# Will this change to a Trainium2 kernel pass its check?

The kernel runs 3 model parts in a row (commandr, nemotron, minicpmd) on the 8 cores of one Trainium2 chip. It is written with Tile and Bass and kept as a source tree under src/, which a build step joins into one file. The check builds it, runs it in the instruction-level simulator with the race detector on, and compares the outputs with a reference. The source before the change passes.

## The change

~~~diff
--- a/src/commandr/plan.py
+++ b/src/commandr/plan.py
@@ -22,8 +22,8 @@
     "c_mixT": (3072, "c_ff0", "n_att"),
     "c_hidT": (5376, "c_ff0", "n_att"),
     "c_part": (2048, "c_out0", "n_att", 5),
-    "c_xown": (1024, "c_ff0", "n_gap", 3),
-    "c_d": (1024, "c_out0", "n_gap", 3),
+    "c_xown": (1024, "c_ff0", "n_gap2", 3),
+    "c_d": (1024, "c_out0", "n_gap2", 3),
     "c_land": (2048, "c_ff6", "hand", 6),
     "y0": (1024, "c_out0", "end", 3),
 }
--- a/src/common/rows.py
+++ b/src/common/rows.py
@@ -38,14 +38,14 @@
         out.append((xh[0:n], n))
     return out
 def flip_rows(pg, out, rows):
-    nc, f, at, place, moves = pg.nc, pg.bank("r_flip", [P, 1024], BF), 0, 0, []
+    nc, place, moves = pg.nc, 0, []
     for x, n in rows:
-        chunks, each = x.shape[1], n // 8
+        f, chunks, each = pg.bank("r_flip", [P, 1024], BF), x.shape[1], n // 8
         for c in range(chunks):
-            nc.tensor.transpose(out=f[:, at + n * c : at + n * (c + 1)], in_=x[:, c, :], identity=pg.const["ident"][0:n, 0:n])
-        src = f[:, at : at + n * chunks].rearrange("p (c i q) -> p c q i", c=chunks, q=8)
+            nc.tensor.transpose(out=f[:, n * c : n * (c + 1)], in_=x[:, c, :], identity=pg.const["ident"][0:n, 0:n])
+        src = f[:, 0 : n * chunks].rearrange("p (c i q) -> p c q i", c=chunks, q=8)
         moves.append((out[:, :, place : place + each].rearrange("p (c q) i -> p c q i", q=8), src))
-        at, place = at + n * chunks, place + each
+        place += each
     for copy, (dst, src) in zip((nc.vector.tensor_copy, nc.scalar.copy), moves):
         copy(out=dst, in_=src)
 
--- a/src/common/tokens.py
+++ b/src/common/tokens.py
@@ -10,12 +10,6 @@
             for token in range(first + r * each, first + (r + 1) * each):
                 table[r, token % P, token // P] = 1.0
     return table
-def pick_table():
-    table = np.zeros((CORES, 8, 32), np.float32)
-    for r in range(CORES):
-        for i in range(8):
-            table[r, i, 8 * (i % 4) + r] = 1.0
-    return table
 def load_table(pg, name, table):
     from_core = pg.nc.inline_tensor(table, name=name)
     out = pg.sb(name, list(table.shape[1:]), F32)
--- a/src/minicpmd/latents.py
+++ b/src/minicpmd/latents.py
@@ -5,21 +5,20 @@
     rows = pg.kept["m_rot"] = pg.sb("m_rot", [P, ST, MINE, R])
     src = pg.ins["minicpmd_rot_past"]
     pg.stream.fill("m_rot", rows, [(rows[:, :, b, :], src[b].rearrange("(p s) c -> p s c", p=P)) for b in range(MINE)])
-def flip_pair(pg, pair, busy=0):
+def flip_pair(pg, pair):
     nc, ident, latT = pg.nc, pg.const["ident"][:], pg.sb(f"m_latT{pair}", [P, 2, 2, ST * P])
     pg.kept["m_latT", pair] = latT
     for i in range(2):
         (lat,) = pg.stream.take(f"m.lat{2 * pair + i}")
         for half in range(2):
             for s0 in range(0, ST, 8):
-                f = pg.bank(f"l_flip{pair}", [P, 1024], BF)
+                f = pg.bank("l_flip", [P, 1024], BF)
                 for s in range(8):
                     nc.tensor.transpose(out=f[:, P * s : P * (s + 1)], in_=lat[:, s0 + s, P * half : P * (half + 1)], identity=ident)
-                copy, busy = nc.scalar.copy if busy > 0 else pg.evac.copy, busy - 1
-                copy(out=latT[:, i, half, P * s0 : P * (s0 + 8)], in_=f[:])
+                pg.evac.copy(out=latT[:, i, half, P * s0 : P * (s0 + 8)], in_=f[:])
                 yield 8 * FLIP_NS
     pg.kept["latents done"] = pair
-def first(pg):
+def flips(pg):
     while "n_gap" not in pg.kept:
         yield None
     yield from flip_pair(pg, 0)
@@ -27,20 +26,18 @@
     rotT, ukT = pg.sb("m_rotT", [P, ST * P]), pg.sb("m_ukT", [NOPE, HEADS, C])
     pg.kept["m_T"] = (rotT, ukT)
     for s0 in range(0, ST, 8):
-        f = pg.bank("l_flip0", [P, 1024], BF)
+        f = pg.bank("l_flip", [P, 1024], BF)
         for s in range(8):
             nc.tensor.transpose(out=f[:, P * s : P * (s + 1)], in_=rows[:, s0 + s].rearrange("p b r -> p (b r)"), identity=ident)
         pg.evac.copy(out=rotT[:, P * s0 : P * (s0 + 8)], in_=f[:])
         yield 8 * FLIP_NS
     for half in range(2):
-        f = pg.bank("l_flip0", [P, 1024], BF)
+        f = pg.bank("l_flip", [P, 1024], BF)
         for h in range(HEADS):
             nc.tensor.transpose(out=f[0:NOPE, P * h : P * (h + 1)], in_=uk[:, half, NOPE * h : NOPE * (h + 1)], identity=ident)
         pg.evac.copy(out=ukT[:, :, P * half : P * (half + 1)], in_=f[0:NOPE, 0 : P * HEADS].rearrange("p (h c) -> p h c", c=P))
         yield 5 * FLIP_NS
+    yield from flip_pair(pg, 1)
     pg.kept["latents begun"] = True
-def second(pg):
-    while "m_q" not in pg.kept:
-        yield None
-    yield from flip_pair(pg, 1, 5)
+    yield 1
 
--- a/src/minicpmd/layer.py
+++ b/src/minicpmd/layer.py
@@ -11,24 +11,21 @@
 def run(pg, meeting, first, y, begun, between, stored):
     nc, g_a, g_m = pg.nc, pg.const["minicpmd_g_a"], pg.const["minicpmd_g_m"]
     pg.stage("m_in")
-    pg.stream.hold(meeting.gather((y[:], first, "R i n -> S (R i) n", {})))
-    third, got, mixT, every = meet(pg)
-    pg.spare.fill(19000, warm=False)
-    down = newtok.project(pg, first, g_a)
-    pg.spare.fill(2000)
+    pieces = [(y[:, 1024 * c : 1024 * (c + 1)], first[:, c, :], "R (g i) f -> S (R i) (g f)", dict(i=MINE)) for c in range(3)]
+    pg.stream.hold(meeting.gather(*pieces))
+    pg.spare.fill(5000, warm=False)
     pg.spare.until(lambda: "y1 parts" in pg.kept)
     nc.sync.dma_start(out=pg.outs[1][0:B, :], in_=y[:], cond=pg.pid == 0)
     h = pg.sb("m_h", [P, KT, B])
     entry.flip_gain(pg, h[:], y[:, 0:D], g_a)
     pg.stage("m_q")
-    pg.kept["m_q"] = True
+    third, got, mixT, every = meet(pg)
     acc = query.project(pg, h)
     scale = entry.spread_scale(pg, entry.row_scale(pg, y[:, 0:D], D, EPS))
     rotT, ukT = pg.kept["m_T"]
     send = query.to_latents(pg, acc, scale, ukT, pg.kept["m_turn"])
     query.scatter(pg, third, got, send)
-    lat, key, lat_row = newtok.finish(pg, down)
-    pg.spare.fill(8000)
+    lat, key, lat_row = newtok.finish(pg, newtok.project(pg, first, g_a))
     new_T = newtok.flip(pg, lat, key)
     q_lat, q_rot = query.arrive(pg, got)
     pg.stage("m_att0")
--- a/src/minicpmd/newtok.py
+++ b/src/minicpmd/newtok.py
@@ -1,11 +1,31 @@
-from src.common.base import ALU, BF, F32, P
+from src.common.base import ACTF, ALU, BF, F32, P
+from src.common.rsqrt import rsqrt
 from src.minicpmd.config import C, D, EPS, KT, MINE, R
-from src.minicpmd.entry import flip_gain, row_scale
+from src.minicpmd.entry import one, row_scale
+WIDE = 256
+def columns(pg, first, gain):
+    nc, f, hm = pg.nc, pg.bank("m_flip", [P, 1024], BF), pg.sb("m_hm", [P, KT, MINE])
+    for c in range(3):
+        for h in range(2):
+            at, groups = 16 * (2 * c + h), 4 if c < 2 else 2
+            nc.tensor.transpose(out=f[:, at : at + 16], in_=first[:, c, P * h : P * (h + 1)], identity=pg.const["ident"][0:16, 0:16])
+            ks = slice(8 * c, 8 * c + 2 * groups)
+            by = gain[:, ks].rearrange("p (g h) -> p g h", h=2)[:, :, h].unsqueeze(2).to_broadcast([P, groups, MINE])
+            out = hm[:, ks, :].rearrange("p (g h) i -> p g h i", h=2)[:, :, h, :]
+            nc.vector.tensor_tensor(out=out, in0=f[:, at : at + MINE * groups].rearrange("p (g i) -> p g i", i=MINE), in1=by, op=ALU.mult)
+    return hm
+def own_scale(pg, first):
+    nc, sums, sq = pg.nc, pg.sb("m_own_sums", [16, 2], F32), pg.sb("m_own_sq", [16, 2 * WIDE])
+    for n, rows, chunks in ((0, 16, slice(0, 2)), (1, 8, slice(2, 3))):
+        src = first[0:rows, chunks, :].rearrange("p c f -> p (c f)")
+        nc.scalar.activation(out=sq[0:rows, 0 : src.shape[1]], in_=src, func=ACTF.Square, accum_out=sums[0:rows, n : n + 1])
+    acc, scale = pg.bank("m_acc"), one(pg, MINE)
+    for n, rows in ((0, 16), (1, 8)):
+        nc.tensor.matmul(out=acc[0:MINE, 0:1], lhsT=pg.const["m_own"][0:rows, :], rhs=sums[0:rows, n : n + 1], start=n == 0, stop=n == 1)
+    rsqrt(pg, scale[:], acc[0:MINE, 0:1], EPS, 1.0 / D)
+    return scale
 def project(pg, first, gain):
-    nc, hm = pg.nc, pg.sb("m_hm", [P, KT, MINE])
-    flip_gain(pg, hm[:], first[:, 0:D], gain)
-    scale = row_scale(pg, first[:, 0:D], D, EPS)
-    (w,) = pg.stream.take("m.kv")
+    nc, hm, scale, (w,) = pg.nc, columns(pg, first, gain), own_scale(pg, first), pg.stream.take("m.kv")
     acc = pg.bank("m_acc")
     for k in range(KT):
         nc.tensor.matmul(out=acc[0:MINE, 0 : C + R], lhsT=hm[:, k, :], rhs=w[:, k, :], start=k == 0, stop=k == KT - 1)
--- a/src/minicpmd/plan.py
+++ b/src/minicpmd/plan.py
@@ -3,7 +3,7 @@
 BUFFERS = {
     "m_rot": (4096, "c_out1", "n_gap"),
     "m_latT0": (16384, "n_gap", "m_att0"),
-    "m_latT1": (16384, "m_q", "m_att1"),
+    "m_latT1": (16384, "n_gap2", "m_att1"),
     "m_rotT": (4096, "n_gap", "m_att1"),
     "m_ukT": (2560, "n_gap", "m_q"),
     "m_row": (64, "c_norm", "c_ff0", 2),
@@ -11,18 +11,20 @@
     "m_swap": (256, "c_qkv", "c_ff0"),
     "m_turn_part": (128, "c_qkv", "c_ff0"),
     "m_turn": (64, "c_qkv", "m_q"),
-    "m_angles": (32, "c_norm", "m_in", 2),
-    "m_gain_c": (512, "c_norm", "m_in"),
-    "m_y": (6144, "n_down", "m_mix"),
-    "m_warm": (16, "m_in", "m_in", 2),
+    "m_angles": (32, "c_norm", "m_q", 2),
+    "m_gain_c": (512, "c_norm", "m_q"),
+    "m_y": (6144, "n_gap2", "m_mix"),
+    "m_warm": (16, "m_q", "m_q", 2),
     "m_sq": (5120, "m_in", "m_q"),
     "m_sq2": (5120, "m_mix", "m_down"),
     "m_one": (4, "m_in", "m_gu", 12),
     "m_diag": (128, "m_in", "m_gu"),
     "m_scale": (128, "m_in", "m_gu", 2),
     "m_h": (1280, "m_in", "m_gu", 2),
-    "m_hm": (160, "m_in", "m_q"),
-    "m_down": (1152, "m_in", "m_q"),
+    "m_hm": (160, "m_q", "m_q"),
+    "m_own_sums": (8, "m_q", "m_q"),
+    "m_own_sq": (1024, "m_q", "m_q"),
+    "m_down": (1152, "m_q", "m_q"),
     "m_new": (512, "m_in", "m_q"),
     "m_key": (256, "m_in", "m_q"),
     "m_key_t": (64, "m_in", "m_q", 2),
@@ -30,7 +32,7 @@
     "m_new_row": (2048, "m_in", "m_att1"),
     "m_q": (320, "m_in", "m_q"),
     "m_send": (2880, "m_q", "m_q"),
-    "m_got": (2304, "m_in", "m_q"),
+    "m_got": (2304, "m_q", "m_q"),
     "m_q_lat": (1024, "m_in", "m_att1"),
     "m_q_rot": (512, "m_in", "m_att1"),
     "m_extra": (8, "m_att0", "m_att1", 2),
@@ -40,11 +42,11 @@
     "m_key_new": (256, "m_att0", "m_att1", 2),
     "m_ctxT": (752, "m_att0", "m_mix"),
     "m_mix": (1280, "m_att1", "m_mix"),
-    "m_mixT": (5120, "m_in", "m_mix"),
+    "m_mixT": (5120, "m_q", "m_mix"),
     "m_y_own": (640, "m_att1", "m_mix"),
     "m_left": (1280, "m_att1", "m_mix"),
     "m_x2_own": (640, "m_mix", "m_down"),
-    "m_x2": (5120, "m_in", "end"),
+    "m_x2": (5120, "m_q", "end"),
     "m_gu": (896, "m_gu", "m_gu", 2),
     "m_glu_t": (768, "m_gu", "m_gu", 2),
     "m_glu_a": (768, "m_gu", "m_gu", 2),
@@ -54,8 +56,7 @@
     "m_all": (10240, "m_down", "end"),
 }
 BANKS = {
-    "l_flip0": (4, 5),
-    "l_flip1": (6, 7),
+    "l_flip": (4, 5),
     "m_flip": (0, 7),
     "m_acc": (2, 3, 4, 5),
     "m_scores": (2, 3, 4, 5),
@@ -71,8 +72,8 @@
 def loads(ins):
     q, kv, o, gate, up, down = (ins[f"minicpmd_w_{n}"] for n in ("q", "kv", "o", "gate", "up", "down"))
     uv = ins["minicpmd_w_uv"].rearrange("(k p) h e -> p k (h e)", p=128)
-    out = [("m.kv", [k_tiles(kv, 0, KT, 0, C + R)], "m_in"), ("m.q", [k_tiles(q, 0, KT, 0, q.shape[1])], "m_q")]
-    out += cache(ins, (2, 3)) + [("m.uv", [uv], "m_mix"), ("m.o", [k_tiles(o, 0, KT, 0, OUT)], "m_mix")]
+    out = [("m.q", [k_tiles(q, 0, KT, 0, q.shape[1])], "m_q"), ("m.kv", [k_tiles(kv, 0, KT, 0, C + R)], "m_q")]
+    out += [("m.uv", [uv], "m_mix"), ("m.o", [k_tiles(o, 0, KT, 0, OUT)], "m_mix")]
     for i, (n0, n1) in enumerate(((0, 384), (384, FF))):
         out += [(f"m.{n}{i}", [k_tiles(w, 0, KT, n0, n1)], "m_gu") for n, w in (("gate", gate), ("up", up))]
     full = FF // 128
--- a/src/minicpmd/tables.py
+++ b/src/minicpmd/tables.py
@@ -1,4 +1,4 @@
-from src.common.base import ALU, BF, F32
+from src.common.base import ALU, BF, F32, X
 from src.common.consts import half_swap
 from src.minicpmd.config import C, MINE, NOPE, R
 HALF = R // 2
@@ -28,4 +28,6 @@
     nc.vector.tensor_scalar(out=part, in0=swap, scalar1=cols[1], scalar2=None, op0=ALU.mult)
     nc.vector.scalar_tensor_tensor(out=turn, in0=eye, scalar=cols[0], in1=part, op0=ALU.mult, op1=ALU.add)
     pg.kept["m_turn"] = turn
+    own = pg.const["m_own"] = pg.sb("m_own", [16, MINE], F32)
+    nc.vector.reduce_sum(out=own[:], in_=pg.const["ident_f"][0:16, 0:16].rearrange("p (g i) -> p i g", i=MINE), axis=X)
 
--- a/src/nemotron/down.py
+++ b/src/nemotron/down.py
@@ -1,40 +1,55 @@
-from src.common.base import ALU, P
+from src.common.base import ALU, P, X
 from src.nemotron.config import CHUNK, CHUNKS, FIRST, FT
 from src.nemotron.out import ROWS
 MATMUL_NS = 265
+def pickers(pg):
+    nc, ident, one, landed = pg.nc, pg.const["ident"], pg.sb("n_pick", [FIRST, 2, 4, 4]), pg.sb("n_pick_land", [P, 16])
+    nc.gpsimd.tensor_copy(out=one[:], in_=ident[0:FIRST, 0:FIRST].rearrange("p (i g h) -> p h g i", g=4, h=2))
+    with nc.allow_low_precision("zeros and ones"):
+        nc.vector.reduce_sum(out=landed[:], in_=ident[:].rearrange("p (r m) -> p m r", m=16), axis=X)
+    pg.const["n_pick"], pg.const["n_pick_land"] = one, landed
+def meet(pg, also):
+    land, warm = pg.sb("n_first_land", [P, CHUNKS * 256]), [pg.sb("n_warm2", [8, 8]) for _ in range(2)]
+    pg.nc.vector.memset(warm[0][:], 0.0)
+    return pg.exchange.scatter((warm[1][:], warm[0][:], "R S f -> S R f", {}), also=[land[:], *also], sends=2 + len(also)), land
 def residual(pg, x1):
-    nc, hi, lo, both = pg.nc, pg.sb("n_hi", [FIRST, CHUNKS, P]), pg.sb("n_lo", [FIRST, CHUNKS, P]), pg.sb("n_hl", [8, 8, CHUNKS, P])
+    nc, hi, lo = pg.nc, pg.sb("n_hi", [FIRST, CHUNKS, P]), pg.sb("n_lo", [FIRST, CHUNKS, P])
     nc.vector.tensor_copy(out=hi[:], in_=x1[0:FIRST])
     nc.vector.tensor_tensor(out=lo[:], in0=x1[0:FIRST], in1=hi[:], op=ALU.subtract)
-    for half, src in enumerate((hi, lo)):
-        for i in range(4):
-            row = 4 * half + i
-            nc.gpsimd.dma_start(out=both[row : row + 1].rearrange("p q c f -> p q (c f)"), in_=src[8 * i : 8 * i + 8].rearrange("p c f -> p (c f)"))
-    return both
-def first(pg, hidT, both, y1, also):
+    return hi, lo
+def first(pg, hidT, halves, meeting, land):
     nc, acc = pg.nc, pg.bank("n_first", (P, CHUNKS + 1, 256))
-    w = [pg.stream.take(f"n.down{c}")[0] for c in range(CHUNKS)]
-    for k in range(FT + 1):
-        for c in range(CHUNKS):
+    for c in range(CHUNKS):
+        (w,) = pg.stream.take(f"n.down{c}")
+        for k in range(FT):
             for g in range(4):
-                out = acc[32 * g : 32 * (g + 1), c, :]
-                if k < FT:
-                    nc.tensor.matmul(out=out, lhsT=hidT[:, k, 0:FIRST], rhs=w[c][:, k, 256 * g : 256 * (g + 1)], start=k == 0 and c != 1, stop=False, skip_group_check=True)
-                else:
-                    nc.tensor.matmul(out=out, lhsT=pg.const["pick"][:], rhs=both[:, 2 * g : 2 * g + 2, c, :], start=False, stop=True, skip_group_check=True)
-    part = pg.sb("n_first", [P, CHUNKS, 256])
-    for cs in (slice(0, 2), slice(2, 3)):
+                right = w[:, k, 256 * g : 256 * (g + 1)]
+                nc.tensor.matmul(out=acc[32 * g : 32 * (g + 1), c, :], lhsT=hidT[:, k, 0:FIRST], rhs=right, start=k == 0 and c != 1, stop=k == FT - 1, skip_group_check=True)
+    part, pairs = pg.sb("n_first", [P, CHUNKS, 256]), (slice(0, 2), slice(2, 3))
+    for cs in pairs:
         pg.evac.copy(out=part[:, cs, :], in_=acc[:, cs, :])
-    items = [(y1[:, c, :], part[:, c, :], "R (g i S) f -> S i (g f)", dict(g=4, i=4)) for c in range(CHUNKS)]
-    return pg.exchange.reduce(*items, also=also, sends=1 + len(also))
+    meeting.scatter((land[:], part[:].rearrange("p c f -> p (c f)"), "R (g S i) n -> S (R g i) n", dict(g=4, i=4)))
+    sums, rows = pg.bank("n_sums", (P, CHUNKS + 1, 256))[0:16], pg.sb("y1_first", [16, CHUNKS, 256])
+    for cs in pairs:
+        for h in range(2):
+            for n, half in enumerate(halves):
+                left = pg.const["n_pick"][:, h].rearrange("p g i -> p (g i)")
+                nc.tensor.matmul(out=sums[:, cs, P * h : P * (h + 1)], lhsT=left, rhs=half[:, cs, :], start=h == n == 0, stop=False, skip_group_check=True)
+    pg.spare.fill(4500)
+    for cs in pairs:
+        flat = land[:, 256 * cs.start : 256 * cs.stop]
+        nc.tensor.matmul(out=sums[:, cs, :].rearrange("p c f -> p (c f)"), lhsT=pg.const["n_pick_land"][:], rhs=flat, start=False, stop=True, skip_group_check=True)
+    nc.vector.tensor_copy(out=rows[:, 0:2, :], in_=sums[:, 0:2, :])
+    nc.scalar.copy(out=rows[:, 2, :], in_=sums[:, 2, :])
+    return rows
 def rest(pg):
     while "n_hidT" not in pg.kept:
         yield None
     hidT, _, _ = pg.kept["n_hidT"]
     nc, w = pg.nc, [pg.stream.take(f"n.down{c}")[0] for c in range(CHUNKS)]
-    d, items = [pg.sb("n_d", [P, CHUNKS, P]) for _ in range(2)], []
+    d, items, smalls = [pg.sb("n_d", [P, CHUNKS, P]) for _ in range(2)], [], pg.sb("n_small", [FIRST * CHUNKS, CHUNK])
     for c in range(CHUNKS):
-        part, small = pg.sb("n_rest", [P, CHUNK]), pg.sb("n_small", [FIRST, CHUNK])
+        part, small = pg.sb("n_rest", [P, CHUNK]), smalls[FIRST * c : FIRST * (c + 1)]
         for n0 in range(0, CHUNK, 512):
             acc = pg.bank("rest_acc")
             for k in range(FT):
@@ -56,8 +71,10 @@
         items += [
             (d[0][32:P, c, :], part[0:96, :], ROWS, dict(i=12, q=8)),
             (d[1][0:32, c, :], part[96:P, :], ROWS, dict(i=4, q=8)),
-            (d[1][32:64, c, :], small[:], ROWS, dict(i=4, q=8)),
+            (d[1][32:64, c, :], small, ROWS, dict(i=4, q=8)),
         ]
+        if c < CHUNKS - 1:
+            pg.stage(f"m_in{c + 1}")
         yield MATMUL_NS * FT // 2
     pg.kept["n_rest"] = (d, items)
     pg.kept["y1 parts"] = True
--- a/src/nemotron/layer.py
+++ b/src/nemotron/layer.py
@@ -51,8 +51,9 @@
     sums, hT = Fold(pg, "n_land", CHUNKS, False), hidden(pg)
     meeting = out.meet(pg, sums, [hT[:]])
     heads(pg, qk, v, mixT)
+    pg.stage("n_wo")
     out.project(pg, mixT, sums, meeting)
-    pg.stage("n_wo")
+    pg.stage("n_gap")
     pg.kept["n_gap"] = True
     x1 = [pg.sb("n_x1", [P, CHUNKS, P], F32) for _ in range(2)]
     def add():
@@ -61,17 +62,17 @@
         for b, (x, n) in enumerate(rows):
             nc.vector.tensor_tensor(out=x1[b][0:n], in0=sums.sums(b), in1=x, op=ALU.add)
     spread(pg, meeting, [(x1[0][:], P), (x1[1][0:64], 64)], "m", hT, (2500, 900, 1800, 9000), add)
-    pg.stage("n_gap")
+    pg.stage("n_gap2")
+    meeting, land = down.meet(pg, also())
     pg.spare.until(lambda: "latents begun" in pg.kept)
-    both = down.residual(pg, x1[0])
+    halves = down.residual(pg, x1[0])
     left()
     between()
     hidT = pg.sb("n_hidT", [P, FT, T])
     ffn.up(pg, hT, hidT)
     pg.stage("n_down")
     y1 = [pg.sb("y1", [P, CHUNKS, P]) for _ in range(2)]
-    first = pg.sb("y1_first", [4, CHUNKS, 1024])
-    meeting = down.first(pg, hidT, both, first[:], also())
     pg.kept["n_hidT"] = (hidT, x1, y1)
-    return y1, first[:].rearrange("p c f -> p (c f)"), meeting
+    first = down.first(pg, hidT, halves, meeting, land)
+    return y1, first, meeting
 
--- a/src/nemotron/plan.py
+++ b/src/nemotron/plan.py
@@ -11,7 +11,7 @@
     "n_mask0": (256, "c_qkv", "n_att"),
     "n_mask1": (128, "c_qkv", "n_att"),
     "n_swap": (256, "c_qkv", "n_qkv"),
-    "n_h_own": (1152, "hand", "n_gap", 2),
+    "n_h_own": (1152, "hand", "n_gap2", 2),
     "n_hT": (9216, "c_ff6", "n_up2"),
     "n_raw": (1920, "n_qkv", "n_att"),
     "n_qk": (1536, "n_qkv", "n_att"),
@@ -22,26 +22,28 @@
     "n_warm": (16, "n_att", "n_att", 2),
     "n_land": (2048, "n_att", "n_gap", 6),
     "n_x1": (1536, "n_wo", "m_mix", 2),
-    "n_hi": (768, "n_gap", "n_down"),
-    "n_lo": (768, "n_gap", "n_down"),
-    "n_hl": (6144, "n_gap", "n_down"),
+    "n_warm2": (16, "n_gap2", "n_gap2", 2),
+    "n_hi": (768, "n_gap2", "n_down"),
+    "n_lo": (768, "n_gap2", "n_down"),
+    "n_first_land": (1536, "n_gap2", "n_down"),
     "n_pos": (768, "n_up0", "n_up2", 3),
-    "n_hidT": (3456, "n_up0", "m_in"),
+    "n_hidT": (3456, "n_up0", "m_in2"),
     "n_first": (1536, "n_down", "m_in"),
     "n_rest": (2048, "n_down", "m_att0", 3),
-    "n_small": (2048, "n_down", "m_att0", 3),
+    "n_small": (2048, "n_down", "m_att0"),
     "y1": (768, "n_down", "end", 2),
-    "y1_first": (6144, "n_down", "m_in"),
+    "y1_first": (1536, "n_down", "m_q"),
 }
 BANKS = {
     "n_qkv": (4, 5, 6, 7, 0),
     "up_acc": (2, 3, 4, 5),
     "n_first": (0,),
+    "n_sums": (4,),
     "rest_acc": (6, 7),
 }
 def loads(ins):
     q, k, v, o, up, down = (ins[f"nemotron_w_{n}"] for n in ("q", "k", "v", "o", "up", "down"))
     out = [("n.qkv", [k_tiles(w, 0, KT, 0, w.shape[1]) for w in (q, k, v)], "n_qkv"), ("n.o", [k_tiles(o, 0, HEADS, 0, o.shape[1])], "n_wo")]
     out += [(f"n.up{i}", [k_tiles(up, 0, KT, 384 * i, 384 * (i + 1))], f"n_up{i}") for i in range(FF // 384)]
-    return out + [(f"n.down{c}", [k_tiles(down, 0, FF // 128, CHUNK * c, CHUNK * (c + 1))], "m_in") for c in range(CHUNKS)]
+    return out + [(f"n.down{c}", [k_tiles(down, 0, FF // 128, CHUNK * c, CHUNK * (c + 1))], ("m_in", "m_in1", "m_in2")[c]) for c in range(CHUNKS)]
 
--- a/src/plan.py
+++ b/src/plan.py
@@ -5,8 +5,8 @@
 from src.nemotron import plan as nemotron
 STAGES = (
     "c_norm", "c_qkv", *(f"c_ff{j}" for j in range(7)), "c_out0", "c_out1", "c_out2", "hand",
-    "n_qkv", "n_att", "n_wo", "n_gap", "n_up0", "n_up1", "n_up2", "n_down",
-    "m_in", "m_q", "m_att0", "m_att1", "m_mix", "m_gu", "m_down", "end",
+    "n_qkv", "n_att", "n_wo", "n_gap", "n_gap2", "n_up0", "n_up1", "n_up2", "n_down",
+    "m_in", "m_in1", "m_in2", "m_q", "m_att0", "m_att1", "m_mix", "m_gu", "m_down", "end",
 )
 PACES = {"c_norm": 4, "c_ff0": 8, "c_out2": 2, "hand": 1, "n_qkv": 6, "n_wo": 4, "n_up0": 6, "n_down": 2, "m_q": 3, "m_att0": 6, "m_att1": 6, "m_mix": 2, "m_gu": 4}
 ALL = ("c_norm", "end")
@@ -19,12 +19,13 @@
     "ones_f": (512, *ALL),
     "own": (12, *ALL),
     "own32": (64, *ALL),
-    "pick": (64, *ALL),
+    "n_pick": (64, *ALL),
+    "n_pick_land": (32, *ALL),
+    "m_own": (16, *ALL),
     "warm": (16, "c_ff0", "c_out0", 4),
     "fold_pick0": (2048, "c_norm", "n_gap"),
     "fold_pick1": (1024, "c_norm", "n_gap"),
     "fold_f": (64, "c_norm", "c_ff0", 2),
-    "pick_f": (128, *ALL),
     "col_rows0": (256, "c_norm", "c_norm"),
     "columns0": (288, *ALL),
     **{f"rs_{x}": (32, *ALL, 2) for x in ("v", "y", "i", "t", "h")},
@@ -45,10 +46,10 @@
     **nemotron.BUFFERS,
     **minicpmd.BUFFERS,
 }
-BANKS = {"flip": (2, 3), "fold": (6, 7), "warm": (1,), "swap": (2, 3), "scores": (4,), "n_scores": (4, 5), "mix": (1,), "r_acc": (0,), "r_flip": (1,), "m_scores2": (2,), **commandr.BANKS, **nemotron.BANKS, **minicpmd.BANKS}
+BANKS = {"flip": (2, 3), "fold": (6, 7), "warm": (1,), "swap": (2, 3), "scores": (4,), "n_scores": (4, 5), "mix": (1,), "r_acc": (0,), "r_flip": (1, 7), "m_scores2": (2,), **commandr.BANKS, **nemotron.BANKS, **minicpmd.BANKS}
 def loads(ins):
     second = nemotron.loads(ins)
-    return commandr.loads(ins) + second[:2] + minicpmd.early(ins) + second[2:] + minicpmd.loads(ins)
+    return commandr.loads(ins) + second[:2] + minicpmd.early(ins) + second[2:5] + minicpmd.cache(ins, (2, 3)) + second[5:] + minicpmd.loads(ins)
 def memory(ins):
     return Plan(STAGES, BUFFERS, sizes(loads(ins)))
 def vectors(ins):
--- a/src/schedule.py
+++ b/src/schedule.py
@@ -21,9 +21,9 @@
     const["group8"] = consts.group_mean(pg, 8)
     const["ones_f"] = consts.ones(pg)
     const["fold"] = fold.pickers(pg)
-    own, pick = tokens.load_table(pg, "own", tokens.own_table()), tokens.load_table(pg, "pick_f", tokens.pick_table())
-    const["pick"], const["own32"] = pg.sb("pick", [8, 32]), pg.sb("own32", [32, 32])
-    nc.gpsimd.tensor_copy(out=const["pick"][:], in_=pick[:])
+    own = tokens.load_table(pg, "own", tokens.own_table())
+    const["own32"] = pg.sb("own32", [32, 32])
+    nemotron_down.pickers(pg)
     nc.gpsimd.tensor_scalar(out=const["own32"][:], in0=const["ident"][0:32, 0:32], scalar1=own[0:32, 0:1], scalar2=None, op0=mybir.AluOpType.mult)
 class Tables:
     def __init__(self, pg):
@@ -42,7 +42,7 @@
     pg.evac, pg.exchange = Evac(pg.nc), Exchange(tc)
     pg.pid = pg.nc.partition_id()
     pg.pid_slice = lambda n, first=0: bass.ds(pg.pid * n + first, n)
-    pg.spare = Spare(pg, commandr.rest(pg), latents.first(pg), nemotron_down.rest(pg), latents.second(pg))
+    pg.spare = Spare(pg, commandr.rest(pg), latents.flips(pg), nemotron_down.rest(pg))
     engines = {mybir.EngineType.PE, mybir.EngineType.Pool, mybir.EngineType.Activation, mybir.EngineType.DVE}
     with Arena(pg, plan.memory(ins), plan.BANKS) as pg.arena, tc.manual_schedule(engines=engines):
         pg.stream = Stream(pg, plan.loads(ins), plan.PACES)
~~~

## Review

The change moves the latent flips, the nemotron down exchange and the minicpmd meeting. The question here is which files src/ holds and where they lie.

~~~text
$ wc -l src/*
    1 src/NAME
  206 src/build.py
   20 src/commandr/angles.py
    6 src/commandr/config.py
   26 src/commandr/ffn.py
   77 src/commandr/layer.py
   63 src/commandr/norm.py
   51 src/commandr/out.py
   45 src/commandr/plan.py
   32 src/commandr/qkv.py
   54 src/common/arena.py
   47 src/common/attention.py
   18 src/common/base.py
   23 src/common/columns.py
   41 src/common/consts.py
   10 src/common/copy.py
   29 src/common/exchange.py
   44 src/common/fold.py
   13 src/common/glu.py
   28 src/common/pipeline.py
   32 src/common/rank0.py
   10 src/common/rotary.py
   50 src/common/rows.py
   20 src/common/rsqrt.py
   30 src/common/spare.py
   15 src/common/store.py
   72 src/common/stream.py
   23 src/common/tokens.py
    6 src/main.py
   72 src/minicpmd/attention.py
    8 src/minicpmd/config.py
   24 src/minicpmd/entry.py
   47 src/minicpmd/ffn.py
   45 src/minicpmd/latents.py
   51 src/minicpmd/layer.py
   48 src/minicpmd/mix.py
   38 src/minicpmd/newtok.py
   82 src/minicpmd/plan.py
   46 src/minicpmd/query.py
   30 src/minicpmd/tables.py
    9 src/nemotron/config.py
   70 src/nemotron/down.py
   19 src/nemotron/ffn.py
   76 src/nemotron/layer.py
   22 src/nemotron/out.py
   46 src/nemotron/plan.py
   23 src/nemotron/qkv.py
   38 src/nemotron/tables.py
   56 src/plan.py
   69 src/schedule.py
   25 src/shards.py
 2036 total
~~~

The listing showed 2036 lines over the source tree, with src/common/arena.py at 54 lines likely holding the placement of tiles. The question is how a tile gets its offset and bank.

~~~text
$ cat -n src/common/arena.py | sed -n '1,54p'
1	from concourse import bass
2	LINE, BANK = 32, 2048
3	LIMIT = 206 * 1024
4	class Plan:
5	    def __init__(self, stages, buffers, loads):
6	        self.order, self.placed = {s: i for i, s in enumerate(stages)}, []
7	        self.buffers, self.loads = {}, {}
8	        sized = []
9	        for name, (size, first, last, *copies) in buffers.items():
10	            each, n = -(-size // LINE) * LINE, (copies or [1])[0]
11	            sized.append((each * n, name, each, self.order[first], self.order[last], n))
12	        for total, name, each, first, last, n in sorted(sized, key=lambda b: (b[3] - b[4], -b[0], b[1])):
13	            at = self._gap(total, first, last)
14	            assert at is not None, f"arena: no room for {name}"
15	            self.placed.append((at, total, first, last))
16	            self.buffers[name] = (at, each, n)
17	        begin = 0
18	        for key, size, last, *earliest in loads:
19	            size, last = -(-size // LINE) * LINE, self.order[last]
20	            begin = max([begin, *(self.order[e] for e in earliest)])
21	            begin, at = next(((s, a) for s in range(begin, last + 1) if (a := self._gap(size, s, last)) is not None), (None, None))
22	            assert at is not None, f"arena: no room for load {key}"
23	            self.placed.append((at, size, begin, last))
24	            self.loads[key] = (at, begin)
25	    def _gap(self, size, first, last):
26	        at = 0
27	        for lo, hi in sorted((o, o + n) for o, n, f, l in self.placed if f <= last and first <= l):
28	            if at + size <= lo:
29	                break
30	            at = max(at, hi)
31	        return at if at + size <= LIMIT else None
32	class Arena:
33	    def __init__(self, pg, plan, banks):
34	        self.plan, self.banks, self.turn, self.stage = plan, banks, {}, 0
35	        self.sbuf = pg.tc.tile_pool(name="arena", bufs=1)
36	        self.psum = pg.tc.tile_pool(name="banks", bufs=1, space=bass.MemoryType.PSUM)
37	    def __enter__(self):
38	        self.sb_pool, self.ps_pool = self.sbuf.__enter__(), self.psum.__enter__()
39	        return self
40	    def __exit__(self, *exc):
41	        self.psum.__exit__(*exc)
42	        self.sbuf.__exit__(*exc)
43	    def _next(self, name, copies):
44	        turn = self.turn.get(name, 0)
45	        self.turn[name] = (turn + 1) % copies
46	        return turn
47	    def sb(self, name, shape, dtype):
48	        at, each, copies = self.plan.buffers[name]
49	        return self.sb_pool.tile(list(shape), dtype, name=name, offset=at + each * self._next(name, copies))
50	    def load(self, key, shape, dtype):
51	        return self.sb_pool.tile(list(shape), dtype, name="w", offset=self.plan.loads[key][0])
52	    def bank(self, name, shape, dtype):
53	        firsts = self.banks[name]
54	        return self.ps_pool.tile(list(shape), dtype, name=name, offset=BANK * firsts[self._next(name, len(firsts))])
~~~

Arena placed each buffer by stage interval, inclusive at both ends, and tiles by fixed offset. The earlier lines left open how the spare work interleaves with the layers. The question is how Spare steps through its generators, and what until and fill do when a generator is not ready.

~~~text
$ cat -n src/common/spare.py | sed -n '1,30p'
1	from src.common.base import P
2	WARM_NS, BATCH = 85, 12
3	class Spare:
4	    def __init__(self, pg, *works):
5	        self.pg, self.works, self.open = pg, list(works), False
6	    def step(self):
7	        while self.works:
8	            try:
9	                return next(self.works[0])
10	            except StopIteration:
11	                self.works.pop(0)
12	        return None
13	    def warm(self, ns):
14	        ident = self.pg.const["ident"][:]
15	        for _ in range(int(ns / (WARM_NS * BATCH))):
16	            acc = self.pg.bank("warm")
17	            for _ in range(BATCH):
18	                self.pg.nc.tensor.matmul(out=acc[:, 0:P], lhsT=ident, rhs=ident, start=True, stop=True)
19	    def fill(self, ns, warm=True):
20	        while ns > 0:
21	            took = self.step()
22	            if took is None:
23	                return self.warm(ns) if warm else None
24	            ns -= took
25	    def settle(self):
26	        while self.open:
27	            self.step()
28	    def until(self, ready):
29	        while not ready():
30	            assert self.step() is not None or ready(), "spare: nothing left that could help"
~~~

The question is how nemotron/layer.py opens, spreads and passes its meetings.

~~~text
$ cat -n src/nemotron/layer.py | sed -n '1,76p'
1	from src.common.attention import attend
2	from src.common.base import ALU, F32, P
3	from src.common.consts import half_swap
4	from src.common.fold import Fold
5	from src.common.rows import flip_rows, layer_norm, load_vector
6	from src.nemotron import down, ffn, out, qkv, tables
7	from src.nemotron.config import BLOCKS, CHUNKS, EPS, FT, HALF, HEADS, KT, SCALE, T
8	from src.common.tokens import PLACES
9	def prepare(pg, rows):
10	    pg.kept["n_turn"] = (*tables.flip(pg, rows), half_swap(pg, "n_swap", pg.const["ident"][:], HALF))
11	    pg.kept["n_masks"] = tables.masks(pg)
12	    for norm in ("a", "m"):
13	        pg.kept["n_norm", norm] = [load_vector(pg, f"n_{v}_{norm}", pg.ins[f"nemotron_{v}_{norm}"], CHUNKS) for v in ("g", "b")]
14	def hidden(pg):
15	    return pg.sb("n_hT", [P, 8, KT, PLACES])
16	def spread(pg, meeting, rows, norm, hT, gaps, add):
17	    own = pg.sb("n_h_own", [P, KT, PLACES])
18	    pg.spare.fill(gaps[0])
19	    pg.evac.spare_vector(True)
20	    add()
21	    xh = layer_norm(pg, rows, EPS, *pg.kept["n_norm", norm], gaps[1])
22	    pg.spare.fill(gaps[2])
23	    flip_rows(pg, own, xh)
24	    wait = meeting.gather((hT[:].rearrange("p r k i -> p r (k i)"), own[:].rearrange("p k i -> p (k i)"), "R p f -> S p R f", {}), ns=14000)
25	    pg.stream.hold(wait)
26	    pg.evac.spare_vector(False)
27	    pg.spare.fill(gaps[3])
28	    pg.spare.settle()
29	def heads(pg, qk, v, mixT):
30	    masks = pg.kept["n_masks"]
31	    def at(b):
32	        return slice(*BLOCKS[b])
33	    def put(b, group, acc):
34	        pg.evac.copy(out=mixT[:, group[0] : group[-1] + 1, at(b)], in_=acc)
35	    for _ in attend(
36	        pg, (tuple(range(HEADS)),), [hi - lo for lo, hi in BLOCKS], SCALE,
37	        lambda h, b: qk[:, h, at(b)], lambda b: qk[:, HEADS, at(b)], lambda b: v[b], lambda b: masks[b], put, "n_scores", lambda b: (128, 256)[b],
38	    ):
39	        pg.spare.fill(1500)
40	        pg.spare.settle()
41	def run(pg, meeting, y0, hT, entered, left, between, also):
42	    nc = pg.nc
43	    rows = [(y0[0][:, 0:CHUNKS, :], P), (y0[1][0:64, 0:CHUNKS, :], 64)]
44	    pg.stage("hand")
45	    spread(pg, meeting, rows, "a", hT, (6000, 1500, 3000, 10500), entered)
46	    pg.spare.until(lambda: "y0 parts" in pg.kept)
47	    pg.stage("n_qkv")
48	    mixT = pg.sb("n_mixT", [P, HEADS, T])
49	    qk, v = qkv.project(pg, hT, *pg.kept["n_turn"])
50	    pg.stage("n_att")
51	    sums, hT = Fold(pg, "n_land", CHUNKS, False), hidden(pg)
52	    meeting = out.meet(pg, sums, [hT[:]])
53	    heads(pg, qk, v, mixT)
54	    out.project(pg, mixT, sums, meeting)
55	    pg.stage("n_wo")
56	    pg.kept["n_gap"] = True
57	    x1 = [pg.sb("n_x1", [P, CHUNKS, P], F32) for _ in range(2)]
58	    def add():
59	        for c in range(1, CHUNKS):
60	            sums.add(c)
61	        for b, (x, n) in enumerate(rows):
62	            nc.vector.tensor_tensor(out=x1[b][0:n], in0=sums.sums(b), in1=x, op=ALU.add)
63	    spread(pg, meeting, [(x1[0][:], P), (x1[1][0:64], 64)], "m", hT, (2500, 900, 1800, 9000), add)
64	    pg.stage("n_gap")
65	    pg.spare.until(lambda: "latents begun" in pg.kept)
66	    both = down.residual(pg, x1[0])
67	    left()
68	    between()
69	    hidT = pg.sb("n_hidT", [P, FT, T])
70	    ffn.up(pg, hT, hidT)
71	    pg.stage("n_down")
72	    y1 = [pg.sb("y1", [P, CHUNKS, P]) for _ in range(2)]
73	    first = pg.sb("y1_first", [4, CHUNKS, 1024])
74	    meeting = down.first(pg, hidT, both, first[:], also())
75	    pg.kept["n_hidT"] = (hidT, x1, y1)
76	    return y1, first[:].rearrange("p c f -> p (c f)"), meeting
~~~

nemotron/layer.py lines 54 to 64 showed out.project ahead of stage n_wo and spread ahead of stage n_gap; the change moves both stage calls. Hazards to weigh: m_latT1 taken before n_gap2, m.lat2 not yet loaded when it is taken. The question of this read is FLIP_NS and the yields of latents.py, which decide at which point m_latT1 and the loads m.lat2 and m.lat3 are reached.

~~~text
$ cat -n src/minicpmd/latents.py | sed -n '1,45p'
1	from src.common.base import BF, P
2	from src.minicpmd.config import C, HEADS, MINE, NOPE, R, ST
3	FLIP_NS = 110
4	def load_rot(pg):
5	    rows = pg.kept["m_rot"] = pg.sb("m_rot", [P, ST, MINE, R])
6	    src = pg.ins["minicpmd_rot_past"]
7	    pg.stream.fill("m_rot", rows, [(rows[:, :, b, :], src[b].rearrange("(p s) c -> p s c", p=P)) for b in range(MINE)])
8	def flip_pair(pg, pair, busy=0):
9	    nc, ident, latT = pg.nc, pg.const["ident"][:], pg.sb(f"m_latT{pair}", [P, 2, 2, ST * P])
10	    pg.kept["m_latT", pair] = latT
11	    for i in range(2):
12	        (lat,) = pg.stream.take(f"m.lat{2 * pair + i}")
13	        for half in range(2):
14	            for s0 in range(0, ST, 8):
15	                f = pg.bank(f"l_flip{pair}", [P, 1024], BF)
16	                for s in range(8):
17	                    nc.tensor.transpose(out=f[:, P * s : P * (s + 1)], in_=lat[:, s0 + s, P * half : P * (half + 1)], identity=ident)
18	                copy, busy = nc.scalar.copy if busy > 0 else pg.evac.copy, busy - 1
19	                copy(out=latT[:, i, half, P * s0 : P * (s0 + 8)], in_=f[:])
20	                yield 8 * FLIP_NS
21	    pg.kept["latents done"] = pair
22	def first(pg):
23	    while "n_gap" not in pg.kept:
24	        yield None
25	    yield from flip_pair(pg, 0)
26	    nc, ident, (uk,), rows = pg.nc, pg.const["ident"][:], pg.stream.take("m.uk"), pg.kept["m_rot"]
27	    rotT, ukT = pg.sb("m_rotT", [P, ST * P]), pg.sb("m_ukT", [NOPE, HEADS, C])
28	    pg.kept["m_T"] = (rotT, ukT)
29	    for s0 in range(0, ST, 8):
30	        f = pg.bank("l_flip0", [P, 1024], BF)
31	        for s in range(8):
32	            nc.tensor.transpose(out=f[:, P * s : P * (s + 1)], in_=rows[:, s0 + s].rearrange("p b r -> p (b r)"), identity=ident)
33	        pg.evac.copy(out=rotT[:, P * s0 : P * (s0 + 8)], in_=f[:])
34	        yield 8 * FLIP_NS
35	    for half in range(2):
36	        f = pg.bank("l_flip0", [P, 1024], BF)
37	        for h in range(HEADS):
38	            nc.tensor.transpose(out=f[0:NOPE, P * h : P * (h + 1)], in_=uk[:, half, NOPE * h : NOPE * (h + 1)], identity=ident)
39	        pg.evac.copy(out=ukT[:, :, P * half : P * (half + 1)], in_=f[0:NOPE, 0 : P * HEADS].rearrange("p (h c) -> p h c", c=P))
40	        yield 5 * FLIP_NS
41	    pg.kept["latents begun"] = True
42	def second(pg):
43	    while "m_q" not in pg.kept:
44	        yield None
45	    yield from flip_pair(pg, 1, 5)
~~~

The question of this read is what nemotron/down.py does in the changed part and after it, in send_rest and add_rest, and with which tiles it meets.

~~~text
$ cat -n src/nemotron/down.py | sed -n '1,70p'
1	from src.common.base import ALU, P
2	from src.nemotron.config import CHUNK, CHUNKS, FIRST, FT
3	from src.nemotron.out import ROWS
4	MATMUL_NS = 265
5	def residual(pg, x1):
6	    nc, hi, lo, both = pg.nc, pg.sb("n_hi", [FIRST, CHUNKS, P]), pg.sb("n_lo", [FIRST, CHUNKS, P]), pg.sb("n_hl", [8, 8, CHUNKS, P])
7	    nc.vector.tensor_copy(out=hi[:], in_=x1[0:FIRST])
8	    nc.vector.tensor_tensor(out=lo[:], in0=x1[0:FIRST], in1=hi[:], op=ALU.subtract)
9	    for half, src in enumerate((hi, lo)):
10	        for i in range(4):
11	            row = 4 * half + i
12	            nc.gpsimd.dma_start(out=both[row : row + 1].rearrange("p q c f -> p q (c f)"), in_=src[8 * i : 8 * i + 8].rearrange("p c f -> p (c f)"))
13	    return both
14	def first(pg, hidT, both, y1, also):
15	    nc, acc = pg.nc, pg.bank("n_first", (P, CHUNKS + 1, 256))
16	    w = [pg.stream.take(f"n.down{c}")[0] for c in range(CHUNKS)]
17	    for k in range(FT + 1):
18	        for c in range(CHUNKS):
19	            for g in range(4):
20	                out = acc[32 * g : 32 * (g + 1), c, :]
21	                if k < FT:
22	                    nc.tensor.matmul(out=out, lhsT=hidT[:, k, 0:FIRST], rhs=w[c][:, k, 256 * g : 256 * (g + 1)], start=k == 0 and c != 1, stop=False, skip_group_check=True)
23	                else:
24	                    nc.tensor.matmul(out=out, lhsT=pg.const["pick"][:], rhs=both[:, 2 * g : 2 * g + 2, c, :], start=False, stop=True, skip_group_check=True)
25	    part = pg.sb("n_first", [P, CHUNKS, 256])
26	    for cs in (slice(0, 2), slice(2, 3)):
27	        pg.evac.copy(out=part[:, cs, :], in_=acc[:, cs, :])
28	    items = [(y1[:, c, :], part[:, c, :], "R (g i S) f -> S i (g f)", dict(g=4, i=4)) for c in range(CHUNKS)]
29	    return pg.exchange.reduce(*items, also=also, sends=1 + len(also))
30	def rest(pg):
31	    while "n_hidT" not in pg.kept:
32	        yield None
33	    hidT, _, _ = pg.kept["n_hidT"]
34	    nc, w = pg.nc, [pg.stream.take(f"n.down{c}")[0] for c in range(CHUNKS)]
35	    d, items = [pg.sb("n_d", [P, CHUNKS, P]) for _ in range(2)], []
36	    for c in range(CHUNKS):
37	        part, small = pg.sb("n_rest", [P, CHUNK]), pg.sb("n_small", [FIRST, CHUNK])
38	        for n0 in range(0, CHUNK, 512):
39	            acc = pg.bank("rest_acc")
40	            for k in range(FT):
41	                right = w[c][:, k, n0 : n0 + 512]
42	                nc.tensor.matmul(out=acc[:], lhsT=hidT[:, k, FIRST : FIRST + P], rhs=right, start=k == 0, stop=k == FT - 1)
43	                if k in (2, 5):
44	                    pg.spare.open = True
45	                    yield MATMUL_NS * 3
46	            pg.spare.open = False
47	            pg.evac.copy(out=part[:, n0 : n0 + 512], in_=acc[:])
48	            yield MATMUL_NS * 3
49	        acc = pg.bank("rest_acc")
50	        for k in range(FT):
51	            for g in range(4):
52	                right = w[c][:, k, 256 * g : 256 * (g + 1)]
53	                nc.tensor.matmul(out=acc[32 * g : 32 * (g + 1), 0:256], lhsT=hidT[:, k, FIRST + P :], rhs=right, start=k == 0, stop=k == FT - 1)
54	        for g in range(4):
55	            pg.evac.copy(out=small[:, 256 * g : 256 * (g + 1)], in_=acc[32 * g : 32 * (g + 1), 0:256])
56	        items += [
57	            (d[0][32:P, c, :], part[0:96, :], ROWS, dict(i=12, q=8)),
58	            (d[1][0:32, c, :], part[96:P, :], ROWS, dict(i=4, q=8)),
59	            (d[1][32:64, c, :], small[:], ROWS, dict(i=4, q=8)),
60	        ]
61	        yield MATMUL_NS * FT // 2
62	    pg.kept["n_rest"] = (d, items)
63	    pg.kept["y1 parts"] = True
64	    yield 1
65	def send_rest(pg):
66	    pg.exchange.reduce(*pg.kept["n_rest"][1], stream="rest")
67	def add_rest(pg):
68	    nc, (_, x1, y1), (d, _) = pg.nc, pg.kept["n_hidT"], pg.kept["n_rest"]
69	    for b, lo, hi in ((0, 32, 64), (0, 64, P), (1, 0, 64)):
70	        nc.vector.tensor_tensor(out=y1[b][lo:hi], in0=x1[b][lo:hi], in1=d[b][lo:hi], op=ALU.add)
~~~

Latents line 3 gives 110 ns per flip, so a pair has eight steps of 880 and m_latT1 may be reached inside spread, before n_gap2. The question is how often layer_norm in rows.py spends its gap, and the order of flip_rows.

~~~text
$ cat -n src/common/rows.py | sed -n '1,50p'
1	from src.common.base import ALU, BF, F32, P
2	from src.common.rsqrt import rsqrt
3	def load_vector(pg, name, vec, chunks):
4	    rows = pg.sb(name, [P, chunks, P])
5	    for c in range(chunks):
6	        src = vec[1024 * c : 1024 * (c + 1)].rearrange("(q f) -> q f", f=P).unsqueeze(0).to_broadcast([P // 8, 8, P])
7	        pg.nc.gpsimd.dma_start(out=rows[:, c, :], in_=src)
8	    return rows
9	def layer_norm(pg, rows, eps, gain, bias, gap):
10	    nc, m = pg.nc, len(rows)
11	    whole, off, rstd = (pg.sb(f"r_{x}", [P, m], F32) for x in ("whole", "off", "rstd"))
12	    both = pg.sb("r_both", [P, m, 2], F32)
13	    nc.vector.memset(both[:], 0.0)
14	    for j, (x, n) in enumerate(rows):
15	        stats = pg.sb("r_stats", [P, 6], F32)
16	        nc.vector.bn_stats(out=stats[0:n, :], in_=x.rearrange("p c f -> p (c f)"))
17	        nc.vector.bn_aggr(out=both[0:n, j, :], in_=stats[0:n, :])
18	    mean, var = both[:, :, 0], both[:, :, 1]
19	    pg.spare.fill(gap)
20	    acc = pg.bank("r_acc")
21	    nc.tensor.matmul(out=acc[:, 0:m], lhsT=pg.const["group8"][:], rhs=mean, start=True, stop=True)
22	    nc.vector.tensor_copy(out=whole[:], in_=acc[:, 0:m])
23	    nc.vector.tensor_tensor(out=off[:], in0=mean, in1=whole[:], op=ALU.subtract)
24	    nc.vector.tensor_tensor(out=off[:], in0=off[:], in1=off[:], op=ALU.mult)
25	    nc.vector.tensor_tensor(out=off[:], in0=off[:], in1=var, op=ALU.add)
26	    acc = pg.bank("r_acc")
27	    nc.tensor.matmul(out=acc[:, 0:m], lhsT=pg.const["group8"][:], rhs=off[:], start=True, stop=True)
28	    centred = []
29	    for j, (x, n) in enumerate(rows):
30	        part = pg.sb(f"r_c{j}", [P, *x.shape[1:]], F32)
31	        nc.vector.scalar_tensor_tensor(out=part[0:n], in0=x, scalar=whole[0:n, j : j + 1], in1=gain[0:n], op0=ALU.subtract, op1=ALU.mult)
32	        centred.append(part)
33	    rsqrt(pg, rstd[:], acc[:, 0:m], eps)
34	    out = []
35	    for j, (x, n) in enumerate(rows):
36	        xh = pg.sb(f"r_xh{j}", [P, *x.shape[1:]])
37	        nc.vector.scalar_tensor_tensor(out=xh[0:n], in0=centred[j][0:n], scalar=rstd[0:n, j : j + 1], in1=bias[0:n], op0=ALU.mult, op1=ALU.add)
38	        out.append((xh[0:n], n))
39	    return out
40	def flip_rows(pg, out, rows):
41	    nc, f, at, place, moves = pg.nc, pg.bank("r_flip", [P, 1024], BF), 0, 0, []
42	    for x, n in rows:
43	        chunks, each = x.shape[1], n // 8
44	        for c in range(chunks):
45	            nc.tensor.transpose(out=f[:, at + n * c : at + n * (c + 1)], in_=x[:, c, :], identity=pg.const["ident"][0:n, 0:n])
46	        src = f[:, at : at + n * chunks].rearrange("p (c i q) -> p c q i", c=chunks, q=8)
47	        moves.append((out[:, :, place : place + each].rearrange("p (c q) i -> p c q i", q=8), src))
48	        at, place = at + n * chunks, place + each
49	    for copy, (dst, src) in zip((nc.vector.tensor_copy, nc.scalar.copy), moves):
50	        copy(out=dst, in_=src)
~~~

The rows.py lines showed layer_norm spends its gap once, so the second pair can begin in the last fill of spread. A further hazard is token order: the old reduce in down.py split rows as (g i S), the new scatter as (g S i). The question is how ffn.py orders the columns of hidT.

~~~text
$ cat -n src/nemotron/ffn.py | sed -n '1,19p'
1	from src.common.base import ACTF, ALU, F32, P
2	from src.common.pipeline import Pipeline
3	from src.nemotron.config import FT, KT, T
4	def up(pg, hT, hidT):
5	    pipe = Pipeline(pg, "n_up")
6	    for j in range(FT):
7	        if j % 3 == 0:
8	            pg.stage(f"n_up{j // 3}")
9	        (w,) = pg.stream.take(f"n.up{j // 3}")
10	        acc, n0, pos = pg.bank("up_acc"), P * (j % 3), pg.sb("n_pos", [P, T], F32)
11	        def evacuate(scalar, vector, done, acc=acc, pos=pos, j=j):
12	            scalar.signal(scalar.after(1).activation(out=pos[:], in_=acc[:, 0:T], func=ACTF.Relu))
13	            src = pos[:].rearrange("p (r i) -> p r i", r=8)
14	            out = hidT[:, j, :].rearrange("p (i r) -> p r i", r=8)
15	            vector.signal(vector.after(other=1).tensor_tensor(out=out, in0=src, in1=src, op=ALU.mult))
16	            done[(scalar.own, 1)] = [acc]
17	            done[(vector.own, 1)] = [pos, hidT]
18	        pairs = ((w[:, k, n0 : n0 + P], hT[:, :, k, :]) for k in range(KT))
19	        pipe.accumulate(acc[:, 0:T], pairs, tiles=[*w.tiles, hT], then=evacuate)
~~~

ffn.py line 14 orders hidT columns as (i r), so column 8i + r is core r's place i, against the new (g S i). The question of this read is how Fold uses fold_pick and n_land in time, since these end at n_gap in the plan.

~~~text
$ cat -n src/common/fold.py | sed -n '1,44p'
1	import numpy as np
2	from src.common.base import CORES, F32, P
3	ROWS = (P, 64)
4	CHUNK = 1024
5	def pick_table(block):
6	    runs = ((0, 4, 0), (32, 12, 4)) if block == 0 else ((0, 8, 0),)
7	    table = np.zeros((ROWS[block], ROWS[block] // CORES), np.float32)
8	    for first, each, place in runs:
9	        for r in range(CORES):
10	            for i in range(each):
11	                table[first + r * each + i, place + i] = 1.0
12	    return table
13	def pickers(pg):
14	    nc, out = pg.nc, []
15	    for block in range(2):
16	        n = ROWS[block]
17	        table, pick, rows = nc.inline_tensor(pick_table(block), name=f"fold{block}"), pg.sb(f"fold_pick{block}", [n, 8, n]), pg.sb("fold_f", [n, n // CORES], F32)
18	        nc.gpsimd.dma_start(out=rows[:], in_=table[:, :])
19	        nc.gpsimd.memset(pick[:], 0.0)
20	        for q in range(8):
21	            nc.gpsimd.tensor_copy(out=pick[:, q, :].rearrange("k (i q) -> k i q", q=8)[:, :, q], in_=rows[:])
22	        out.append(pick)
23	    return out
24	class Fold:
25	    def __init__(self, pg, name, chunks, natural):
26	        self.pg, self.pattern = pg, "R (S i) n -> S (R i) n" if natural else "R (i S) n -> S (R i) n"
27	        self.land = [[pg.sb(name, [ROWS[b], CHUNK]) for b in range(2)] for _ in range(chunks)]
28	        self.acc = [pg.bank("fold", (P, chunks, P)) for _ in range(2)]
29	    def outs(self):
30	        return [t[:] for chunk in self.land for t in chunk]
31	    def items(self, c, part_a, part_b):
32	        (a, b), pattern = self.land[c], self.pattern
33	        return (
34	            (a[0:32], part_a[0:32], pattern, dict(i=4)),
35	            (a[32:P], part_a[32:P], pattern, dict(i=12)),
36	            (b[:], part_b, pattern, dict(i=8)),
37	        )
38	    def add(self, c):
39	        for block, pick in enumerate(self.pg.const["fold"]):
40	            n, land = ROWS[block], self.land[c][block]
41	            for q in range(8):
42	                self.pg.nc.tensor.matmul(out=self.acc[block][0:n, c, :], lhsT=pick[:, q, :], rhs=land[:, P * q : P * (q + 1)], start=q == 0, stop=q == 7)
43	    def sums(self, block):
44	        return self.acc[block][0 : ROWS[block]]
~~~

fold.py line 26 reads nemotron rows as (i S), in line with ffn.py line 14, so the token order hazard stands. The question of this read is when attention.py picks up m_latT1 and whether it waits for the keys that the removed generator second set.

~~~text
$ cat -n src/minicpmd/attention.py | sed -n '1,72p'
1	from src.common.base import ACTF, ALU, BF, F32, P, X
2	from src.minicpmd.config import ALL_HEADS, MINE, NOPE, S, SCALE, ST
3	STEP = 512
4	def stat(pg, n=1):
5	    return pg.sb("m_stat", [P, n], F32)
6	def new_scores(pg, q_lat, q_rot, new_T):
7	    nc, acc, out = pg.nc, pg.bank("m_acc"), pg.sb("m_extra", [P, 2], F32)
8	    for b in range(MINE):
9	        at = acc[NOPE * (b % 2) : NOPE * (b % 2 + 1), b // 2 : b // 2 + 1]
10	        for part in range(3):
11	            left = q_lat[:, part, b, :] if part < 2 else q_rot[:, b, :]
12	            nc.tensor.matmul(out=at, lhsT=left, rhs=new_T[:, part, b : b + 1], start=part == 0, stop=part == 2)
13	    nc.vector.tensor_copy(out=out[:], in_=acc[:, 0:2])
14	    return out
15	def scores(pg, pair, q_lat, q_rot, rotT):
16	    pg.spare.until(lambda: pg.kept["latents done"] >= pair)
17	    nc, banks, tops, latT = pg.nc, [], stat(pg, S // STEP), pg.kept["m_latT", pair]
18	    for c in range(S // STEP):
19	        s, cols = pg.bank("m_scores"), slice(STEP * c, STEP * (c + 1))
20	        for part in range(3):
21	            for i in range(2):
22	                b = 2 * pair + i
23	                left, right = (q_lat[:, part, b, :], latT[:, i, part, cols]) if part < 2 else (q_rot[:, b, :], rotT[:, cols])
24	                nc.tensor.matmul(out=s[NOPE * i : NOPE * (i + 1), :], lhsT=left, rhs=right, start=part == 0, stop=part == 2)
25	        nc.vector.reduce_max(out=tops[:, c : c + 1], in_=s[:], axis=X)
26	        banks.append(s)
27	    return banks, tops
28	def weights(pg, pair, banks, tops, extra):
29	    nc, low, sums, part = pg.nc, stat(pg), stat(pg, S // STEP + 1), stat(pg)
30	    nc.vector.reduce_max(out=low[:], in_=tops[:], axis=X)
31	    nc.vector.tensor_tensor(out=low[:], in0=low[:], in1=extra[:, pair : pair + 1], op=ALU.max)
32	    nc.vector.tensor_scalar(out=low[:], in0=low[:], scalar1=-SCALE, scalar2=None, op0=ALU.mult)
33	    p = pg.sb("m_p", [P, S + 1])
34	    for c, src in enumerate((*(s[:] for s in banks), extra[:, pair : pair + 1])):
35	        out = p[:, STEP * c : STEP * c + src.shape[1]]
36	        nc.scalar.activation(out=out, in_=src, func=ACTF.Exp, bias=low[:, 0:1], scale=SCALE, accum_out=sums[:, c : c + 1])
37	    total = stat(pg)
38	    nc.vector.reduce_sum(out=total[:], in_=sums[:], axis=X)
39	    nc.vector.reciprocal(out=part[:], in_=total[:])
40	    nc.vector.tensor_scalar(out=p[:], in0=p[:], scalar1=part[:, 0:1], scalar2=None, op0=ALU.mult)
41	    return p
42	def flip(pg, p):
43	    nc, ident, keys = pg.nc, pg.const["ident"][:], pg.sb("m_keys", [P, ST, P])
44	    for s0 in range(0, ST, 4):
45	        f = pg.bank("m_flip", [P, 1024], BF)
46	        for st in range(4):
47	            nc.tensor.transpose(out=f[:, P * st : P * (st + 1)], in_=p[:, P * (s0 + st) : P * (s0 + st + 1)], identity=ident)
48	        pg.evac.copy(out=keys[:, s0 : s0 + 4, :].rearrange("p s n -> p (s n)"), in_=f[:, 0 : 4 * P])
49	    f, last = pg.bank("m_flip", [P, 1024], BF), pg.sb("m_key_new", [1, P])
50	    nc.tensor.transpose(out=f[0:1, 0:P], in_=p[:, S : S + 1], identity=ident)
51	    nc.vector.tensor_copy(out=last[:], in_=f[0:1, 0:P])
52	    return keys, last
53	def mix(pg, pair, keys, last, lat_row, ctxT):
54	    nc, acc = pg.nc, pg.bank("m_ctx", (P, 2, 2, ALL_HEADS))
55	    for i in range(2):
56	        b, cols = 2 * pair + i, slice(NOPE * i, NOPE * i + ALL_HEADS)
57	        (lat,) = pg.stream.take(f"m.lat{b}")
58	        for half in range(2):
59	            c = slice(P * half, P * (half + 1))
60	            for st in range(ST):
61	                nc.tensor.matmul(out=acc[:, half, i, :], lhsT=lat[:, st, c], rhs=keys[:, st, cols], start=st == 0, stop=False)
62	            nc.tensor.matmul(out=acc[:, half, i, :], lhsT=lat_row[:, b, c], rhs=last[:, cols], start=False, stop=True)
63	    pg.evac.copy(out=ctxT[:, :, 0:ALL_HEADS, 2 * pair : 2 * pair + 2], in_=acc[:].rearrange("p a i h -> p a h i"))
64	def attend(pg, q_lat, q_rot, rotT, new_T, lat_row, ctxT):
65	    extra = new_scores(pg, q_lat, q_rot, new_T)
66	    first = weights(pg, 0, *scores(pg, 0, q_lat, q_rot, rotT), extra)
67	    second = scores(pg, 1, q_lat, q_rot, rotT)
68	    keys = flip(pg, first)
69	    second = weights(pg, 1, *second, extra)
70	    mix(pg, 0, *keys, lat_row, ctxT)
71	    pg.stage("m_att1")
72	    mix(pg, 1, *flip(pg, second), lat_row, ctxT)
~~~

attention.py lines 16 to 25 wait for "latents done" at the pair before taking latT, and flips still sets it through flip_pair. The question of this read is how tokens.py assigns tokens to cores and places, which fixes the token that column 8i + r of hidT stands for.

~~~text
$ cat -n src/common/tokens.py | sed -n '1,23p'
1	import numpy as np
2	from src.common.base import CORES, F32, P
3	RUNS = ((0, 4, 0), (32, 12, 4), (128, 8, 16), (192, 8, 24), (256, 16, 32))
4	PLACES = 24
5	TILE_RUNS = (RUNS[0:2], RUNS[2:4], RUNS[4:5])
6	def own_table():
7	    table = np.zeros((CORES, P, len(TILE_RUNS)), np.float32)
8	    for first, each, _ in RUNS:
9	        for r in range(CORES):
10	            for token in range(first + r * each, first + (r + 1) * each):
11	                table[r, token % P, token // P] = 1.0
12	    return table
13	def pick_table():
14	    table = np.zeros((CORES, 8, 32), np.float32)
15	    for r in range(CORES):
16	        for i in range(8):
17	            table[r, i, 8 * (i % 4) + r] = 1.0
18	    return table
19	def load_table(pg, name, table):
20	    from_core = pg.nc.inline_tensor(table, name=name)
21	    out = pg.sb(name, list(table.shape[1:]), F32)
22	    pg.nc.gpsimd.dma_start(out=out[:], in_=from_core[pg.pid_slice(1), :, :].rearrange("o p t -> (o p) t"))
23	    return out
~~~

tokens.py line 3 gives core r the tokens 4r to 4r + 3 of the first 32 as places 0 to 3, and pick_table (lines 13 to 18) puts core r's place i at row 8i + r of a 32-row group of the accumulator.

## Verdict

1. The change replaces the nemotron down reduce by a scatter into n_first_land plus matmuls into n_sums, moves the second pair of latent flips ahead of ffn.up and splits stages.
2. Token order decides. ffn.py line 14 writes hidT as (i r): column 8i + r is place i of core r. down.py line 22 keeps that order in each 32-row group of the accumulator. The old reduce (line 28) split rows as (g i S), and pick_table (tokens.py lines 13 to 18) added core r's residual at 8(i % 4) + r. The new scatter splits rows as (g S i), so core S receives rows 4S + i: for S = 0, place 0 of cores 0 to 3. The n_pick residual is the receiver's own place i. Partial sums of other tokens are added, so y1_first and what follows are wrong.
3. m_latT1 is planned from n_gap2 but likely taken inside spread's last fill (pair 0 takes 8 steps of 880 ns); by then add and layer_norm have used n_land, fold_pick and r_ tiles. attention.py line 16 still waits for "latents done".
4. n_sums spans banks 4 and 5; the spare work in its fill uses rest_acc, banks 6 and 7. In that fill rest makes six steps of 795 ns, before its first stage call.
5. Open: placement of m.lat2 and m.lat3 by n_gap was not computed. It weighs less than step 2.

Forecast: wrong values.

## The check

~~~text
tile_stack_commandr_nemotron_minicpmd.py: 49 modules, 1912 lines
Relative error of output 0 in the simulator: 4.562e-03
Relative error of output 1 in the simulator: 2.874e-01
Relative error of output 2 in the simulator: 6.041e-01
E   AssertionError: relative error 2.874375e-01 > 2e-2 in output 1
E   assert 0.287437504652853 < 0.02
1 failed
~~~

## Finding the cause

The check confirmed wrong values: output 1 has relative error 2.874e-01 and output 2 has 6.041e-01, while output 0 passes at 4.562e-03. The question is whether restoring the (g i S) split of the scattered rows brings outputs 1 and 2 under 2e-2.

The assertion names output 1, with relative error 2.874e-01 against 2e-2; output 2 is also off at 6.041e-01, and output 0 is right. The scatter in first of src/nemotron/down.py splits the 128 rows of part as (g S i), a split that the change introduced. ffn.py line 14 lays the columns of hidT out as (i r), so row 32g + 8i + S of part belongs to core S, place i. The scatter sends rows 32g + 4S + i to core S instead, which for core 0 are place 0 of cores 0 to 3. The n_pick matmuls add the receiver's own residual at place i, so the first 32 rows of output 1 mix tokens, and minicpmd computes output 2 from these rows.

~~~diff
--- a/src/nemotron/down.py
+++ b/src/nemotron/down.py
@@ -28,7 +28,7 @@
     part, pairs = pg.sb("n_first", [P, CHUNKS, 256]), (slice(0, 2), slice(2, 3))
     for cs in pairs:
         pg.evac.copy(out=part[:, cs, :], in_=acc[:, cs, :])
-    meeting.scatter((land[:], part[:].rearrange("p c f -> p (c f)"), "R (g S i) n -> S (R g i) n", dict(g=4, i=4)))
+    meeting.scatter((land[:], part[:].rearrange("p c f -> p (c f)"), "R (g i S) n -> S (R g i) n", dict(g=4, i=4)))
     sums, rows = pg.bank("n_sums", (P, CHUNKS + 1, 256))[0:16], pg.sb("y1_first", [16, CHUNKS, 256])
     for cs in pairs:
         for h in range(2):
~~~

The check should pass: each core then receives its own four tokens in all four column groups, the sum over cores and the residual match, and outputs 1 and 2 likely fall below 2e-2. The kernel already built and ran to the end, and the scatter keeps its sizes and its semaphore.

~~~text
tile_stack_commandr_nemotron_minicpmd.py: 49 modules, 1912 lines
Relative error of output 0 in the simulator: 4.562e-03
Relative error of output 1 in the simulator: 7.403e-03
Relative error of output 2 in the simulator: 8.498e-03
1 passed
~~~

## Why

In src/nemotron/ffn.py, hidT is written with columns in the order (i r), so row 32g + 8i + S of the tile part in src/nemotron/down.py holds place i of core S. The changed scatter into n_first_land split these rows as (g S i) and sent core S the rows 32g + 4S + i, while the n_pick matmuls added the receiver's own residual at place i. Outputs 1 and 2 had relative errors of 2.874e-01 and 6.041e-01. With that one pattern set to (g i S), and nothing else altered, the check passed with 7.403e-03 and 8.498e-03, which isolates the cause.

The check passed where the exchange split the rows of part in the order in which ffn.py writes hidT, as in the earlier reduce and the repaired scatter, and failed where i and S were swapped.

Read before the verdict: src/common/arena.py:1-54, src/common/spare.py:1-30, src/nemotron/layer.py:1-76, src/minicpmd/latents.py:1-45, src/nemotron/down.py:1-70, src/common/rows.py:1-50, src/nemotron/ffn.py:1-19, src/common/fold.py:1-44, src/minicpmd/attention.py:1-72, src/common/tokens.py:1-23.
